# Will this change to a Trainium2 kernel pass its check?

The kernel runs 3 model parts in a row (bitnet, griffin, tinyllama) on the 8 cores of one Trainium2 chip. It is written with Tile and Bass and kept as a source tree under src/, which a build step joins into one file. The check builds it, runs it in the instruction-level simulator with the race detector on, and compares the outputs with a reference. The source before the change passes.

## The change

~~~diff
--- a/src/banks.py
+++ b/src/banks.py
@@ -35,6 +35,6 @@
     "shared": (6,),
     "y2": (2,),
     "tangle": (2,),
-    "warm": (3, 0, 0, 0, 2, 3),
+    "warm": (3, 1, 0, 0, 0, 2, 3),
 }
 
--- a/src/bitnet/layer.py
+++ b/src/bitnet/layer.py
@@ -67,14 +67,15 @@
     return chunks
 def feed_forward(k, x1, handover, meanwhile):
     w = k.stream
-    rest = ffn.rest_weights(k, w["b_wg"], w["b_wu"])
-    meanwhile()
     hidden = [k.tile(f"b_hid{i}") for i in range(4)]
-    ffn.clear_rests(k, hidden)
-    keep_warm(k, 2.5)
     with exchange(k, hidden) as ex:
+        rest = ffn.rest_weights(k, w["b_wg"], w["b_wu"])
+        meanwhile()
+        ffn.clear_rests(k, hidden)
+        keep_warm(k, 2.5)
         rstd = Rstd(k, "b_n2", handover.rows, D, power=1)
         ffn.up(k, ex, hidden, handover.chunks, rstd, w["b_wg"], w["b_wu"], rest)
+    keep_warm(k, 3.0)
     w.window(IN_DOWN, hidden[1][:, 0, :])
     handover, shared = HandOver(k, ("g_sq", "g_x", "g_row", "g_rows"), 2), Shared(k, hidden, x1[2])
     for n in range(3):
--- a/src/griffin/layer.py
+++ b/src/griffin/layer.py
@@ -9,7 +9,7 @@
 def run(k, y0, handover, rates, conv, last_output, send_next):
     w, x = k.stream, [y0[:, i, :] for i in range(2)]
     u, z = ([k.tile(f"g_{n}{i}") for i in range(2)] for n in "uz")
-    keep_warm(k, 2.5)
+    keep_warm(k, 4.0)
     for tiles, engine in ((range(10), "dve"), (range(10, 16), "act")):
         branches.gain_weights(k, w["g_wu"], tiles, engine)
     branches.gain_weights(k, w["g_wy"], range(8), "act")
@@ -24,7 +24,7 @@
         gates.recurrence(k, ex, z, u, w["g_wr"], w["g_wi"], own_u, side, rates)
     w.window(IN_OUT, z[0][:, 0, 0, :])
     last_output.turn(1)
-    keep_warm(k, 2.0)
+    keep_warm(k, 5.0)
     handover = HandOver(k, ("g_sq1_", "g_x1g", "g_row1", "g_rows1"), 2)
     with exchange(k, handover.outs) as ex:
         x1 = ffn.output_projection(k, ex, handover, z, w["g_wo"], x)
@@ -34,9 +34,9 @@
     with exchange(k, hidden) as ex:
         started = ffn.start_up(k, handover.chunks, Rstd(k, "g_n2", handover.rows, D), w["g_wg"], w["g_wup"])
         ffn.finish_up(k, ex, hidden, handover.chunks, started, w["g_wup"])
-    w.window(IN_PROJECT, hidden[2][:, 0, 0, :])
+    w.window(IN_PROJECT, hidden[1][:, 0, 0, :])
     gathered = k.tile("t_x")
-    keep_warm(k, 3.0)
+    keep_warm(k, 5.0)
     with exchange(k, [gathered]) as ex:
         y = ffn.down(k, hidden, w["g_wd"], x1)
         send_next(ex, gathered, y)
~~~

## Review

The diff moves the call of ffn.rest_weights, meanwhile, clear_rests and keep_warm into the exchange block of feed_forward and retimes several keep_warm calls. Starting from that hunk in src/bitnet/layer.py: which calls stand around it?

~~~text
$ cat -n src/bitnet/layer.py | sed -n '1,80p'
1	from src.bitnet import angles, attend, embed, ffn, qkv, wo
2	from src.bitnet.config import D, SCALE
3	from src.bitnet.shared import Shared
4	from src.bitnet.weights import load_last_head
5	from src.common.base import OP
6	from src.common.consts import Consts
7	from src.common.exchange import exchange
8	from src.common.handover import HandOver
9	from src.common.kernel import Rank
10	from src.common.norms import Rstd
11	from src.common.warm import keep_warm, prepare
12	from src.windows import AFTER_MIX, IN_BRANCHES, IN_DOWN, IN_UP, START
13	def load(k, after_input):
14	    x, gain = embed.load_input(k)
15	    after_input()
16	    k.rank = Rank(k.nc.sync)
17	    k.stream.window(START)
18	    k.rank_dve = Rank(k.nc.vector)
19	    k.consts = Consts(k)
20	    mask = attend.make_mask(k)
21	    prepare(k)
22	    table = angles.load_angles(k)
23	    k.last_head = load_last_head(k)
24	    angles.double(k, table)
25	    return x, gain, table, mask
26	def turned_input(k, x, gain):
27	    k.sums = k.tile("b_ss")
28	    embed.squares(k, x, 0, "act")
29	    embed.squares(k, x, 1, "dve")
30	    hT = embed.turn_input(k, x, gain)
31	    embed.squares(k, x, 2, "act")
32	    return hT, embed.norm(k)
33	def pair_keys_values(k, hT, rstd, table):
34	    w, vT = k.stream, k.tile("b_vT")
35	    rope = qkv.Rope(k, 0, "b_kT0", qkv.project_all(k, "kv", hT, w["b_wk"]))
36	    k.nc.scalar.copy(vT[:], qkv.project_all(k, "kv", hT, w["b_wv"]))
37	    k.scaled_sign = k.tile("b_scaled_sign")
38	    k.nc.vector.tensor_scalar(k.scaled_sign[:], k.consts.sign[:], SCALE**0.5, None, op0=OP.mult)
39	    tables = angles.turn_angles(k, table, embed.spread_norm(k, rstd))
40	    return tables, rope.finish(tables), qkv.turn_values(k, 0, vT, rstd)
41	def attention(k, hT, rstd, table, mask):
42	    w, last, chunks = k.stream, [k.tile(f"b_{n}4T") for n in "kv"], [k.tile(f"b_mix{i}") for i in range(3)]
43	    with exchange(k, [*last, *chunks], 4) as ex:
44	        tables, keys, values = pair_keys_values(k, hT, rstd, table)
45	        half_tables, k.mask, half = angles.half_tables(k, tables), attend.half_mask(k, mask), k.tile("b_hT_half")
46	        embed.take_half(k, half[:], hT)
47	        rope0 = qkv.query(k, 0, hT, w["b_wq"])
48	        share = qkv.project_all(k, "kv", hT, k.last_head, slice(0, 2 * qkv.KV_SHARE))
49	        query0 = rope0.finish(tables, k.nc.vector)
50	        qkv.send_last_head(k, ex, share, last)
51	        rows0 = attend.Rows(k, 0, attend.scores(k, 0, query0, keys))
52	        rope1 = qkv.query(k, 1, hT, w["b_wq"])
53	        rows0 = rows0.normalized()
54	        query1 = rope1.finish(tables)
55	        turned0 = attend.turn(k, 0, rows0)
56	        rope2 = qkv.query(k, 2, half, w["b_wq"])
57	        ex.gather(chunks[0][:], attend.mix(k, 0, turned0, values)[:])
58	        rows1 = attend.Rows(k, 1, attend.scores(k, 1, query1, keys))
59	        query2 = rope2.finish(half_tables)
60	        last_keys = qkv.Rope(k, 1, "b_kT1", last[0], in_psum=False).finish(tables)
61	        turned1 = attend.turn(k, 1, rows1.normalized())
62	        ex.gather(chunks[1][:], attend.mix(k, 1, turned1, values)[:])
63	        rows2 = attend.Rows(k, 2, attend.scores(k, 2, query2, last_keys))
64	        last_values = qkv.turn_values(k, 1, last[1], rstd)
65	        turned2 = attend.turn(k, 2, rows2.normalized())
66	        ex.gather(chunks[2][:].rearrange("p a (b t) -> p (a b) t", b=2), attend.mix(k, 2, turned2, last_values)[:])
67	    return chunks
68	def feed_forward(k, x1, handover, meanwhile):
69	    w = k.stream
70	    rest = ffn.rest_weights(k, w["b_wg"], w["b_wu"])
71	    meanwhile()
72	    hidden = [k.tile(f"b_hid{i}") for i in range(4)]
73	    ffn.clear_rests(k, hidden)
74	    keep_warm(k, 2.5)
75	    with exchange(k, hidden) as ex:
76	        rstd = Rstd(k, "b_n2", handover.rows, D, power=1)
77	        ffn.up(k, ex, hidden, handover.chunks, rstd, w["b_wg"], w["b_wu"], rest)
78	    w.window(IN_DOWN, hidden[1][:, 0, :])
79	    handover, shared = HandOver(k, ("g_sq", "g_x", "g_row", "g_rows"), 2), Shared(k, hidden, x1[2])
80	    for n in range(3):
~~~

The lines showed that feed_forward opens exchange on the four hidden tiles after clear_rests, and that window(IN_DOWN) follows the block. The change puts clear_rests on the same tiles inside exchange, imported at line 7 from src.common.exchange. What does entering that block do to the tiles?

~~~text
$ cat -n src/common/exchange.py | sed -n '1,80p'
1	from contextlib import contextmanager
2	from concourse.replica_groups import get_cc_xor_peer_info
3	from concourse import mybir
4	from src.common.base import GROUP, RANKS
5	GATHER = "R p c -> S p R c"
6	GATHER_ROWS = "R p c -> S (R p) c"
7	SENDS = "sends"
8	def merged(view, kept):
9	    if len(view.shape) <= kept + 1:
10	        return view
11	    first, last = ["abc"[:kept], "xyz"[: len(view.shape) - kept]]
12	    return view.rearrange(f"{' '.join(first)} {' '.join(last)} -> {' '.join(first)} ({' '.join(last)})")
13	class Exchange:
14	    def __init__(self, k, cc):
15	        self.k, self.cc, self.used = k, cc, 0
16	    def _next(self):
17	        self.used += 1
18	        return self.cc.sems[self.used - 1]
19	    def gather(self, dst, src, pattern=GATHER):
20	        self.gather_all([(dst, src)], pattern)
21	    def gather_all(self, pairs, pattern=GATHER):
22	        sem, inc = self._next(), 0
23	        if pattern == GATHER:
24	            pairs = [(merged(dst, 2), merged(src, 1)) for dst, src in pairs]
25	        for dst, src in pairs:
26	            inc += self.cc.remote_dma_broadcast_einops(dst, src, remote_sem=sem, repeat=pattern)
27	            self.k.tc.add_to_no_dep_group(SENDS, self.cc.last_trigger.ins)
28	        self.cc.wait_inc(sem, inc, acquire=[dst for dst, _ in pairs])
29	    def to_first(self, whole, pairs):
30	        sem, pool = self._next(), [mybir.EngineType.Pool]
31	        for arm in self.k.tc.SwitchCoreId(pool):
32	            rank = arm.logical % RANKS
33	            if rank:
34	                to = get_cc_xor_peer_info(arm.logical, rank, node_id_4=arm.node_id_4)
35	                for slot, source in pairs:
36	                    self.cc.remote_dma(
37	                        slot(rank),
38	                        source,
39	                        remote_sem=sem,
40	                        pid=to.peer_pid,
41	                        routing_id=to.peer_routing_id,
42	                        dma_engine_mask=to.peer_dma_mask,
43	                    )
44	            else:
45	                self.cc.wait_entry_barrier(synchronizes=[whole])
46	                peers = (get_cc_xor_peer_info(arm.logical + r, r, node_id_4=arm.node_id_4) for r in range(1, RANKS))
47	                engines = sum(bin(peer.peer_dma_mask).count("1") for peer in peers)
48	                self.cc.wait_inc(sem, engines * len(pairs), acquire=[whole])
49	def reads_gathered(k, inst):
50	    k.tc.declare_no_dep(inst.ins, group=SENDS, reason="the arrivals cover the data")
51	    return inst
52	@contextmanager
53	def exchange(k, outs, gathers=None, stream=None):
54	    if stream is None:
55	        k.exchanges += 1
56	        stream = "ab"[k.exchanges % 2]
57	    with k.tc.collective(replica_groups=GROUP, shared_outs=[o[:] for o in outs], sems=gathers or len(outs), stream=stream) as cc:
58	        yield Exchange(k, cc)
~~~

The first lines of layer.py named ffn.rest_weights, clear_rests and up but did not show their bodies or what meanwhile is. From the diff's calls into src/bitnet/ffn.py: which engine writes which rows of the hidden tiles in clear_rests, and what does up send into them?

~~~text
$ cat -n src/bitnet/ffn.py | sed -n '1,80p'
1	from src.bitnet.config import OWN_HIDDEN, REST, REST_AT, REST_ROWS, T, hidden_chunks, model_chunks
2	from src.bitnet.wo import COLUMNS
3	from src.common.base import AF, OP, P
4	from src.common.gated import Job, run
5	from src.common.linear import Output
6	from src.common.stream import Weight
7	MAIN = 256
8	def rest_weights(k, wg, wu):
9	    tiles = [k.tile(f"b_wr_{i}") for i in range(5)]
10	    for tile, gate, lift in zip(tiles, wg.tiles, wu.tiles):
11	        k.nc.gpsimd.memset(tile[:, :, REST:REST_AT], 0.0)
12	        for at, source in ((0, gate), (REST_AT, lift)):
13	            k.nc.gpsimd.tensor_copy(tile[:, :, at : at + REST], source[:, :, OWN_HIDDEN - REST :])
14	    return Weight(tiles, 4)
15	def clear_rests(k, gathered):
16	    k.nc.vector.memset(gathered[3][32:REST_AT], 0.0)
17	def activate(r3):
18	    def steps(s, job, ready):
19	        nc, (a, b, c), n = s.k.nc, job.scratch, job.result.shape[0]
20	        if n == P:
21	            relu = s.signal(nc.scalar.activation(a[:], job.gate, AF.Relu), "act")
22	            s.wait(nc.scalar, relu)
23	            s.wait(nc.vector, s.signal(nc.scalar.activation(b[:], a[:], AF.Square), "act"))
24	            scaled = s.signal(nc.vector.tensor_tensor(c[:], b[:], r3[:], op=OP.mult), "dve")
25	            lift = job.lift
26	        else:
27	            s.wait(nc.scalar, *ready)
28	            copied = s.signal(nc.scalar.copy(a[:n], job.lift), "act")
29	            s.wait(nc.vector, *ready)
30	            once = s.signal(nc.vector.scalar_tensor_tensor(b[:n], job.gate, 0.0, r3[:n], op0=OP.max, op1=OP.mult), "dve")
31	            s.wait(nc.vector, once)
32	            scaled = s.signal(nc.vector.scalar_tensor_tensor(c[:n], job.gate, 0.0, b[:n], op0=OP.max, op1=OP.mult), "dve")
33	            lift, ready = a[:n], [copied]
34	        s.wait(nc.vector, *ready, scaled)
35	        return s.signal(nc.vector.tensor_tensor(job.result, lift, c[:n], op=OP.mult), "dve")
36	    return steps
37	def up(k, ex, gathered, chunks, rstd, wg, wu, wr):
38	    sources = model_chunks(chunks)
39	    every = [s for chunk in sources for s in chunk]
40	    banks = [k.arena.bank("gu") for _ in range(6)]
41	    gates, lifts = ([Output(banks[at + i][:, 0:T], w, slice(i, 3 * P, 3)) for i in range(3)] for at, w in ((0, wg), (3, wu)))
42	    for n, chunk in enumerate(sources):
43	        for gate in gates:
44	            gate.add(k, chunk, n == 2)
45	    rstd.totals()
46	    lifts[0].add(k, every[:16], False)
47	    r3 = rstd.spread()
48	    lifts[0].add(k, every[16:], True)
49	    mine = [k.tile(f"b_hid_mine{i}") for i in range(4)]
50	    scratch = [[k.tile(f"b_h_{n}{i}") for n in "abc"] for i in range(4)]
51	    jobs = [
52	        Job(gates[i].view, lifts[i], every if i else None, scratch[i], mine[i][:], mine[i], [banks[i], banks[3 + i]])
53	        for i in range(3)
54	    ]
55	    bank = k.arena.bank("rest")
56	    last = Output(bank[:REST_ROWS, 0:T], wr, slice(0, REST_ROWS))
57	    rest, lift = mine[3][:REST], last.view[REST_AT:REST_ROWS]
58	    jobs.append(Job(last.view[0:REST], last, every, scratch[3], rest, mine[3], [bank], lift))
59	    run(k, "b_up", jobs, activate(r3), [*wu.tiles, *wr.tiles, *chunks, r3])
60	    for out, source in zip(gathered[:3], mine):
61	        ex.gather(out[:], source[:])
62	    ex.gather_all([(gathered[3][0:REST, 1:9, :], rest), (gathered[3][REST_AT:REST_ROWS, 0:8, :], rest)])
63	def down(k, chunks, weights, x1, done):
64	    main, tail = k.tile("b_y_main_mine"), k.tile("b_y_tail_mine")
65	    outputs = [Output(k.arena.bank("down")[:, 0:T], weights, c) for c in COLUMNS[:2]]
66	    sources = hidden_chunks(chunks)
67	    for n in range(3):
68	        for out in outputs:
69	            out.add(k, sources[n], False)
70	    for i, out in enumerate(outputs):
71	        out.add(k, sources[3], True)
72	        k.nc.vector.tensor_tensor(main[:, i, :], out.view[:, 0:MAIN], x1[i][:, 0:MAIN], op=OP.add)
73	        done(i, main)
74	    for i, out in enumerate(outputs):
75	        k.nc.vector.tensor_tensor(tail[:, i, :], out.view[:, MAIN:], x1[i][:, MAIN:], op=OP.add)
76	    return main, tail
~~~

exchange.py lines 52-58 pass the hidden tiles as shared_outs to tc.collective; ffn.py line 16 memsets rows 32 to REST_AT of gathered[3] on the vector engine, and line 62 sends peers' rows 0:REST and REST_AT:REST_ROWS into that tile. What are REST, REST_AT and REST_ROWS, so do the memset rows meet the arriving rows?

~~~text
$ grep -rnE 'REST\b|REST_AT|REST_ROWS|OWN_HIDDEN|b_hid|b_wr_|rest_weights|clear_rests' src
src/griffin/config.py:5:OWN_HIDDEN = 512
src/griffin/config.py:8:HIDDEN_COLUMNS = [slice(i, OWN_HIDDEN, 4) for i in range(4)]
src/griffin/plan.py:4:from src.griffin.config import OWN, OWN_HIDDEN, T
src/griffin/plan.py:12:    *weight_plan("g_wg", 16, OWN_HIDDEN, 4, 4, 9),
src/griffin/plan.py:13:    *weight_plan("g_wup", 16, OWN_HIDDEN, 4, 5, 9),
src/bitnet/config.py:12:OWN_HIDDEN = 432
src/bitnet/config.py:13:REST = 48
src/bitnet/config.py:14:REST_AT = 64
src/bitnet/config.py:15:REST_ROWS = REST_AT + REST
src/bitnet/config.py:22:    return [*full, [(24 + a, chunks[3][:REST_ROWS, 2 * a + 1, :]) for a in range(4)]]
src/bitnet/layer.py:70:    rest = ffn.rest_weights(k, w["b_wg"], w["b_wu"])
src/bitnet/layer.py:72:    hidden = [k.tile(f"b_hid{i}") for i in range(4)]
src/bitnet/layer.py:73:    ffn.clear_rests(k, hidden)
src/bitnet/shared.py:1:from src.bitnet.config import HALF, HALF_TOKENS, REST_ROWS, hidden_chunks
src/bitnet/shared.py:10:        k, half, chunk = self.k, self.k.tile(f"b_hidh{n}")[:], self.chunks[n][:]
src/bitnet/shared.py:12:            half, chunk = half[:REST_ROWS], chunk[:REST_ROWS, 1:9, :].rearrange("p (a b) t -> p a b t", b=2)[:, :, 0, :]
src/bitnet/plan.py:1:from src.bitnet.config import HALF, KV_SHARE, OWN, OWN_HIDDEN, REST_ROWS, T, TILES
src/bitnet/plan.py:8:    *[(f"b_wg_{i}", [P, 4, OWN_HIDDEN], BF, 0, 4) for i in range(5)],
src/bitnet/plan.py:9:    *[(f"b_wu_{i}", [P, 4, OWN_HIDDEN], BF, 0, 4) for i in range(5)],
src/bitnet/plan.py:10:    *[(f"b_wr_{i}", [P, 4, REST_ROWS], BF, 3, 4) for i in range(5)],
src/bitnet/plan.py:66:    *[(f"b_hid_mine{i}", [P, T], BF, 4, 5) for i in range(4)],
src/bitnet/plan.py:67:    *[(f"b_hid{i}", [P, 8, T], BF, 4, 5) for i in THREE],
src/bitnet/plan.py:68:    ("b_hid3", [P, 9, T], BF, 4, 5),
src/bitnet/plan.py:69:    *[(f"b_hidh{i}", [P, 8, HALF], BF, 5, 13) for i in THREE],
src/bitnet/plan.py:70:    ("b_hidh3", [P, 4, HALF], BF, 5, 13),
src/bitnet/weights.py:1:from src.bitnet.config import KV_SHARE, OWN_HIDDEN, REST, REST_AT, SHARED, TILES, TWO
src/bitnet/weights.py:34:                    rows = w.rearrange("(r q) c -> r q c", q=OWN_HIDDEN)[:, 0 : 3 * P, :]
src/bitnet/weights.py:38:            k.nc.gpsimd.memset(tile[32:REST_AT], 0.0)
src/bitnet/weights.py:42:                    rows = w.rearrange("(a b q) c -> b q a c", b=2, q=OWN_HIDDEN)[b, 3 * P :]
src/bitnet/weights.py:43:                    out.append((tile[b * REST_AT : b * REST_AT + REST, :, at : at + w.shape[1]], rows))
src/bitnet/ffn.py:1:from src.bitnet.config import OWN_HIDDEN, REST, REST_AT, REST_ROWS, T, hidden_chunks, model_chunks
src/bitnet/ffn.py:8:def rest_weights(k, wg, wu):
src/bitnet/ffn.py:9:    tiles = [k.tile(f"b_wr_{i}") for i in range(5)]
src/bitnet/ffn.py:11:        k.nc.gpsimd.memset(tile[:, :, REST:REST_AT], 0.0)
src/bitnet/ffn.py:12:        for at, source in ((0, gate), (REST_AT, lift)):
src/bitnet/ffn.py:13:            k.nc.gpsimd.tensor_copy(tile[:, :, at : at + REST], source[:, :, OWN_HIDDEN - REST :])
src/bitnet/ffn.py:15:def clear_rests(k, gathered):
src/bitnet/ffn.py:16:    k.nc.vector.memset(gathered[3][32:REST_AT], 0.0)
src/bitnet/ffn.py:49:    mine = [k.tile(f"b_hid_mine{i}") for i in range(4)]
src/bitnet/ffn.py:56:    last = Output(bank[:REST_ROWS, 0:T], wr, slice(0, REST_ROWS))
(43 lines in all)
~~~

exchange.py line 57 calls tc.collective with shared_outs, and those lines did not show when peers may write into a shared output. From that call: where in the library is collective defined, and where are shared_outs and the entry barrier handled?

~~~text
$ grep -rnE 'shared_outs|def collective|entry_barrier' lib/concourse
(library or docs, not printed)
~~~

src/bitnet/config.py lines 13-15 give REST 48, REST_AT 64 and REST_ROWS 112, so the memset of rows 32 to 63 meets the arriving rows 0 to 47 at rows 32 to 47. The lib grep pointed to lib/concourse/kernels/custom_comms/integration.py line 7088 for collective. Where in that file are shared_outs and its entry barrier emitted?

~~~text
$ grep -rnE 'shared_outs|entry_barrier|alloc_barrier|entry_inc|barrier_inc' lib/concourse/kernels/custom_comms/integration.py
(library or docs, not printed)
~~~

The same lib grep pointed to lib/concourse/tile.py lines 692 to 1120, where the handle's broadcast calls _entry_barrier_wait_once. Where does that handle wait for the entry barrier?

~~~text
$ cat -n lib/concourse/tile.py | sed -n '880,959p'
(library or docs, not printed)
~~~

integration.py showed no shared_outs at all, and tile.py lines 895-959 showed dma_start calling _entry_barrier_wait_once, but not what the entry signals. So the entry lies elsewhere in tile.py: where does that file signal readiness for shared_outs?

~~~text
$ grep -rnE 'def collective|shared_outs|_hold_writers|alloc_barrier|releases=|ready|synchronizes=' lib/concourse/tile.py
(library or docs, not printed)
~~~

That grep pointed to tile.py lines 605-692, the description of the collective's ready signal. Rows 32 to 47 of gathered[3] are the candidate for a data race. Which uses of a shared output does the ready signal wait for?

~~~text
$ cat -n lib/concourse/tile.py | sed -n '600,679p'
(library or docs, not printed)
~~~

Lines 605-629 put the ready signal on Pool and leave data readiness to wait_inc, but did not state which accesses the signal waits for. From the class TileCollectiveContext at line 603: where in lib/concourse is that context made, and which nearby lines hand shared outputs to the ready signal?

~~~text
$ grep -rnE 'TileCollectiveContext\(|def _?(open_)?collective\w*\(|release=\[?\*?.*shared|shared_outs: |barrier_signals ?=|\*shared_outs|in shared_outs' lib/concourse
(library or docs, not printed)
~~~

The grep pointed to tile.py lines 2429-2527, where shared_outs join shared_aps and are named as release on entry, and to line 2559 for closing. Does the ready signal release only accesses traced before the block, or is a write traced inside also held back from the arrivals?

~~~text
$ cat -n lib/concourse/tile.py | sed -n '2466,2545p'
(library or docs, not printed)
~~~

Lines 2482-2506 release shared_aps at the entry signal, traced before the yield, and show nothing holding arrivals for a later write. From the diff's meanwhile, keep_warm and exchange names: which lines open an exchange, and which sites take the bank list warm?

~~~text
$ grep -rnE 'feed_forward|meanwhile|keep_warm|with exchange\(|"warm"|bank\("(gu|down|warm|rest)|def (bank|load_input|prepare)' src
src/griffin/gates.py:5:def prepare(k):
src/griffin/layer.py:5:from src.common.warm import keep_warm
src/griffin/layer.py:12:    keep_warm(k, 2.5)
src/griffin/layer.py:16:    with exchange(k, u) as ex:
src/griffin/layer.py:21:    with exchange(k, [*z, last_output.tails]) as ex:
src/griffin/layer.py:27:    keep_warm(k, 2.0)
src/griffin/layer.py:29:    with exchange(k, handover.outs) as ex:
src/griffin/layer.py:33:    keep_warm(k, 3.0)
src/griffin/layer.py:34:    with exchange(k, hidden) as ex:
src/griffin/layer.py:39:    keep_warm(k, 3.0)
src/griffin/layer.py:40:    with exchange(k, [gathered]) as ex:
src/griffin/ffn.py:29:    banks = [k.arena.bank("gu") for _ in range(6)]
src/griffin/branches.py:4:def prepare(k):
src/schedule.py:11:from src.common.warm import keep_warm
src/schedule.py:45:        keep_warm(k, 5.0)
src/banks.py:38:    "warm": (3, 0, 0, 0, 2, 3),
src/common/warm.py:5:def prepare(k):
src/common/warm.py:8:def keep_warm(k, microseconds: float):
src/common/warm.py:9:    ps = k.arena.bank("warm")
src/common/arena.py:35:    def bank(self, name: str, dtype=F32):
src/tinyllama/layer.py:7:    with exchange(k, [mixed, *outs, every]) as ex:
src/tinyllama/qkv.py:38:def queries_key_value(k, x, weights, angles, meanwhile):
src/tinyllama/qkv.py:44:    ps, done = project(k, x, weights["t_wq"], "tq"), meanwhile()
src/bitnet/layer.py:11:from src.common.warm import keep_warm, prepare
src/bitnet/layer.py:43:    with exchange(k, [*last, *chunks], 4) as ex:
src/bitnet/layer.py:68:def feed_forward(k, x1, handover, meanwhile):
src/bitnet/layer.py:71:    meanwhile()
src/bitnet/layer.py:74:    keep_warm(k, 2.5)
src/bitnet/layer.py:75:    with exchange(k, hidden) as ex:
src/bitnet/layer.py:82:    with exchange(k, handover.outs) as ex:
src/bitnet/layer.py:91:def run(k, after_input, meanwhile):
src/bitnet/layer.py:101:    with exchange(k, handover.outs) as ex:
src/bitnet/layer.py:104:    return feed_forward(k, x1, handover, meanwhile)
src/bitnet/ffn.py:40:    banks = [k.arena.bank("gu") for _ in range(6)]
src/bitnet/ffn.py:55:    bank = k.arena.bank("rest")
src/bitnet/ffn.py:65:    outputs = [Output(k.arena.bank("down")[:, 0:T], weights, c) for c in COLUMNS[:2]]
src/bitnet/embed.py:6:def load_input(k):
~~~

The grep showed no exchange line naming meanwhile's body, so a nested exchange stays open; it did show six old keep_warm sites (schedule.py 45, bitnet/layer.py 74, griffin/layer.py 12, 27, 33, 39), matching six old warm banks, so seven now match seven. The question for the check: does the memset of rows 32 to 63 of b_hid3 race with arrivals in rows 32 to 47?

## Verdict

1. The change opens exchange(k, hidden) before rest_weights, meanwhile, clear_rests and keep_warm, adds one keep_warm with one bank entry, lengthens others, and moves the IN_PROJECT window from hidden[2] to hidden[1].
2. clear_rests (ffn.py 16) memsets rows 32 to 63 of b_hid3 on the vector engine. The gather at ffn.py 62 lets peers write rows 0 to 47, slots 1 to 8 of that tile (REST is 48, config.py 13). Rows 32 to 47 are written by both.
3. Before, the memset was traced ahead of the entry signal, whose release names shared_outs (tile.py 2429, 2487), so peers heard the signal after the memset.
4. Now the signal is traced on entry, at high priority (2481), ahead of the memset. Peers may send once they hear it, and no line read orders the memset before their sends. This core's own wait_inc (exchange.py 28) covers later reads and writes, not the peers' writes.
5. Seven keep_warm sites against seven entries closes the count. The safety of bank 1 in the new place, what meanwhile opens, earlier allocation of the hidden tiles and the earlier window were not read to the end and remain open.
6. The unordered memset weighs most: the arrivals and the local write of rows 32 to 47 likely show as a data race.

Forecast: data race.

## The check

~~~text
tile_stack_bitnet_griffin_tinyllama.py: 51 modules, 1856 lines
E   concourse.bass_interp.WorkerRaceCondition: Worker process crashed during simulation: 1 (exit code 1), 3 (exit code -15), 7 (exit code 1), 8 (exit code 1)
E   Worker 1 raised bass_rust.RaceCondition: Multi-core race on b_hid3_939: prior op issued by core 0, current op issued by core 7 (detected on core 0)
E   WRITE(b_hid3_939) without proper synchronization with prior op WRITE(b_hid3_939) which is core 0 DVE instruction #100, but this WRITE is only synchronized with core 0 DVE instructions through #88.
E   Prior Instruction I-984 : DVE Memset wait:S[DMAHOSTGEN3_88]>=48 out=[dt.uint32@b_hid3_939_set+46080:[[1440, 32], [1, 1440]]] mode=Const constant=0  update:S[DVE_88]++1 layer=timed_kernel
E   Current Instruction I-1222 :  PL RemoteDMABroadcastHostgenTriggerAnt wait:S[Activation_88]>=49 out=[dt.bfloat16@b_hid3_939_set+320:[[2880, 48], [1, 2560]]] in=[dt.bfloat16@b_hid_mine3_1102_set:[[320, 48], [1, 320]]] contiguous_bytes=640 remote_sem=128 remote_sem_name=collective_3_88 local_sem_update=SyncUpdate(sync_type='semaphore', id=158, ant_name='DMAHOSTGEN3_88', update_mode='sem-add-imm', update_value=16, update_reg=None) src_stride_d=0 src_stride_i=262144 src_stride_j=0 dst_stride_s=640 dst_stride_i=262144 dst_stride_j=0 dim_i=48 dim_j=1 dst_shared=False cce=0 cce_dtype=0 replica_group_size=8 port_peer_only=False  layer=timed_kernel
E   Prior WRITE AP: PhysicalAccessPattern(ap=[[1440, 32], [1, 1440]], offset=46080, dtype=dt.uint32, dynamic_ap_info=None, memref='b_hid3_939', memsetref='b_hid3_939_set', shape_register=None, bass_ap=None)
E   Current WRITE AP: PhysicalAccessPattern(ap=[[2880, 48], [1, 320]], offset=2560, dtype=dt.bfloat16, dynamic_ap_info=None, memref='b_hid3_939', memsetref='b_hid3_939_set', shape_register=None, bass_ap=None)
E   Shadow view of prior WRITE:807
E   Shadow view of current WRITE:1064
E   Prior Instruction Traceback:
E     File "test_sim_stack_bitnet_griffin_tinyllama.py", line 1161, in test_tile_stack_bitnet_griffin_tinyllama
E       _rtest()
E     File "test_sim_stack_bitnet_griffin_tinyllama.py", line 867, in test_tile_stack_bitnet_griffin_tinyllama
E       _ret = tile_stack_bitnet_griffin_tinyllama_kernel(tc, ins, outs)
E     File "src/main.py:5, in tile_stack_bitnet_griffin_tinyllama_kernel
E       schedule__run(tc, ins, outs)
E     File "src/schedule.py:54, in schedule__run
E       schedule__layers(k)
E     File "src/schedule.py:33, in schedule__layers
E       y0, tail, handover, shared = bitnet_layer__run(k, after_input, before_up)
E     File "src/bitnet/layer.py:105, in bitnet_layer__run
E       return bitnet_layer__feed_forward(k, x1, handover, meanwhile)
E     File "src/bitnet/layer.py:74, in bitnet_layer__feed_forward
E       bitnet_ffn__clear_rests(k, hidden)
E     File "src/bitnet/ffn.py:16, in bitnet_ffn__clear_rests
E       k.nc.vector.memset(gathered[3][32:bitnet_config__REST_AT], 0.0)
E   Current Instruction Traceback:
E     File "test_sim_stack_bitnet_griffin_tinyllama.py", line 1161, in test_tile_stack_bitnet_griffin_tinyllama
E       _rtest()
E     File "test_sim_stack_bitnet_griffin_tinyllama.py", line 867, in test_tile_stack_bitnet_griffin_tinyllama
E       _ret = tile_stack_bitnet_griffin_tinyllama_kernel(tc, ins, outs)
E     File "src/main.py:5, in tile_stack_bitnet_griffin_tinyllama_kernel
E       schedule__run(tc, ins, outs)
E     File "src/schedule.py:54, in schedule__run
E       schedule__layers(k)
E     File "src/schedule.py:33, in schedule__layers
E       y0, tail, handover, shared = bitnet_layer__run(k, after_input, before_up)
E     File "src/bitnet/layer.py:105, in bitnet_layer__run
E       return bitnet_layer__feed_forward(k, x1, handover, meanwhile)
E     File "src/bitnet/layer.py:77, in bitnet_layer__feed_forward
...
E       trigger = self.tc.nc.gpsimd.remote_dma_broadcast_einops(
E     File "concourse/bass.py", line 830, in remote_dma_broadcast_einops
E   (The other workers' errors are in this exception's `raised`, and on stderr.)
1 failed
~~~

## Finding the cause

The output answered yes: the DVE memset from ffn.py line 16 races with core 7's broadcast into rows 0 to 47 of b_hid3. The traceback names before_up in src/schedule.py line 33 as meanwhile. What does before_up do, and does it open an exchange?

~~~text
$ grep -rnE . src/schedule.py
1:from src.banks import BANKS
2:from src.bitnet import layer as bitnet
3:from src.bitnet import result as out0
4:from src.bitnet import weights as bitnet_weights
5:from src.bitnet.plan import PLAN as BITNET
6:from src.common import consts, vectors, warm
7:from src.common.arena import Arena
8:from src.common.kernel import Kernel
9:from src.common.outputs import store_on_first
10:from src.common.stream import Stream, landed_plan
11:from src.common.warm import keep_warm
12:from src.griffin import branches, gates
13:from src.griffin import layer as griffin
14:from src.griffin import result as out1
15:from src.griffin import weights as griffin_weights
16:from src.griffin.plan import PLAN as GRIFFIN
17:from src.inputs import VECTOR_ROWS, load_vectors
18:from src.tinyllama import angles, cache, qkv
19:from src.tinyllama import layer as tinyllama
20:from src.tinyllama import weights as tinyllama_weights
21:from src.tinyllama.plan import PLAN as TINYLLAMA
22:from src.windows import LANDED, WINDOWS
23:PLAN = [*consts.PLAN, *warm.PLAN, *landed_plan(LANDED), *vectors.plan(VECTOR_ROWS), *BITNET, *GRIFFIN, *TINYLLAMA]
24:LOADS = [*bitnet_weights.LOADS, *griffin_weights.LOADS, *tinyllama_weights.LOADS]
25:def layers(k):
26:    made = {}
27:    def after_input():
28:        k.vectors = load_vectors(k)
29:        made["angles"] = angles.load(k)
30:    def before_up():
31:        made["rates"], made["conv"] = gates.prepare(k), branches.prepare(k)
32:        made["angles"] = angles.spread(k, made["angles"])
33:    y0, tail, handover, shared = bitnet.run(k, after_input, before_up)
34:    output0, all1, all_shared = out0.Output(k, tail, handover.chunks), k.tile("g_y_all"), k.tile("b_y_shared")
35:    blocks = cache.query_blocks(k)
36:    send_x3 = lambda ex, gathered, y: qkv.send(k, ex, gathered, y)
37:    y1, x3 = griffin.run(k, y0, handover, made["rates"], made["conv"], output0, send_x3)
38:    turned = out1.turn_output(k, y1)
39:    def other_outputs(ex):
40:        out1.send(k, ex, all1, turned)
(54 lines in all)
~~~

The traceback places clear_rests at line 74 of the changed src/bitnet/layer.py and up at line 77, inside the exchange block. Which exact lines stand in feed_forward now, so that clear_rests can be put ahead of the entry signal while rest_weights, meanwhile and keep_warm stay inside?

~~~text
$ cat -n src/bitnet/layer.py | sed -n '66,106p'
66	        ex.gather(chunks[2][:].rearrange("p a (b t) -> p (a b) t", b=2), attend.mix(k, 2, turned2, last_values)[:])
67	    return chunks
68	def feed_forward(k, x1, handover, meanwhile):
69	    w = k.stream
70	    hidden = [k.tile(f"b_hid{i}") for i in range(4)]
71	    with exchange(k, hidden) as ex:
72	        rest = ffn.rest_weights(k, w["b_wg"], w["b_wu"])
73	        meanwhile()
74	        ffn.clear_rests(k, hidden)
75	        keep_warm(k, 2.5)
76	        rstd = Rstd(k, "b_n2", handover.rows, D, power=1)
77	        ffn.up(k, ex, hidden, handover.chunks, rstd, w["b_wg"], w["b_wu"], rest)
78	    keep_warm(k, 3.0)
79	    w.window(IN_DOWN, hidden[1][:, 0, :])
80	    handover, shared = HandOver(k, ("g_sq", "g_x", "g_row", "g_rows"), 2), Shared(k, hidden, x1[2])
81	    for n in range(3):
82	        shared.take(n)
83	    with exchange(k, handover.outs) as ex:
84	        def done(i, y):
85	            ex.gather(handover.chunks[i][:], y[:, i, :])
86	            handover.square(i, y[:, i, :])
87	        y, tail = ffn.down(k, hidden, w["b_wd"], x1, done)
88	        handover.send_squares(ex)
89	    shared.take(3)
90	    w.window(IN_BRANCHES, handover.chunks[0][:, 0, 0, :])
91	    return y, tail, handover, shared
92	def run(k, after_input, meanwhile):
93	    x, gain, table, mask = load(k, after_input)
94	    own = embed.load_own_input(k)
95	    k.vectors.load_cut(k)
96	    hT, rstd = turned_input(k, x, gain)
97	    chunks = attention(k, hT, rstd, table, mask)
98	    k.stream.window(AFTER_MIX, sent="b_mix_mine1")
99	    xT = embed.turn_own_input(k, *own)
100	    k.vectors.turn(k)
101	    handover = HandOver(k, ("b_sq", "b_x1g", "b_row", "b_rows"), 3)
102	    with exchange(k, handover.outs) as ex:
103	        x1 = wo.output_projection(k, ex, handover, chunks, k.stream["b_wo"], xT)
104	    k.stream.window(IN_UP, handover.chunks[0][:, 0, :])
105	    return feed_forward(k, x1, handover, meanwhile)
~~~

schedule.py lines 30-32 show before_up calling gates.prepare, branches.prepare and angles.spread, with no exchange in those three lines; their bodies, and so their engines and tiles, were not shown. layer.py lines 70-77 show the memset traced behind the entry. Does tracing only clear_rests ahead of the entry clear the race and let the kernel pass?

The message names a write-write race on b_hid3: core 0's DVE Memset (ffn.py line 16, rows 32 to 63) against core 7's broadcast with 48 rows, which is the gather of rows 0 to REST at ffn.py line 62. Rows 32 to 47 belong to both. The entry signal of exchange releases accesses to shared_outs when the block opens (tile.py lines 2429 and 2487). The change moved ffn.clear_rests to layer.py line 74, behind the entry at line 71, so the signal no longer covers the memset. Core 7 is synchronized with core 0's DVE through instruction 88, while the memset is instruction 100. Tracing the memset between the allocation and the entry puts it back under the signal; the other moved calls can stay inside the block.

~~~diff
--- a/src/bitnet/layer.py
+++ b/src/bitnet/layer.py
@@ -68,10 +68,10 @@
 def feed_forward(k, x1, handover, meanwhile):
     w = k.stream
     hidden = [k.tile(f"b_hid{i}") for i in range(4)]
+    ffn.clear_rests(k, hidden)
     with exchange(k, hidden) as ex:
         rest = ffn.rest_weights(k, w["b_wg"], w["b_wu"])
         meanwhile()
-        ffn.clear_rests(k, hidden)
         keep_warm(k, 2.5)
         rstd = Rstd(k, "b_n2", handover.rows, D, power=1)
         ffn.up(k, ex, hidden, handover.chunks, rstd, w["b_wg"], w["b_wu"], rest)
~~~

The race on b_hid3 should be gone, because the ready signal again waits for the memset. The kernel likely passes; the bank 1 entry for the new keep_warm and the earlier IN_PROJECT window were not traced to the end and are the remaining doubts.

~~~text
tile_stack_bitnet_griffin_tinyllama.py: 51 modules, 1856 lines
Relative error of output 0 in the simulator: 5.014e-03
Relative error of output 1 in the simulator: 6.482e-03
Relative error of output 2 in the simulator: 6.534e-03
1 passed
~~~

The fix was run again with one part left out at a time (lines of the changed kernel):
- src/bitnet/layer.py:71: needed; without it: E   concourse.bass_interp.WorkerFailure: Worker process crashed during simulation: 2 (exit code 1), 4 (exit code 1), 7 (exit code 1)
- src/bitnet/layer.py:74: needed; without it: E   concourse.bass_interp.WorkerRaceCondition: Worker process crashed during simulation: 1 (exit code 1), 2 (exit code 1), 3 (exit code 1), 4 (exit code 1), 6 (exit code 1), 8 (exit code 1)

## Why

In src/bitnet/ffn.py, line 16 zeroes rows 32 to 63 of b_hid3 and line 62 gathers peers' data into rows 0 to 47, so rows 32 to 47 have two writers. The change traced the memset inside the exchange block, which takes b_hid3 among its shared_outs (src/common/exchange.py, line 57). The race detector named core 0's DVE Memset, instruction 100, against core 7's broadcast, synchronized with that DVE through instruction 88. Tracing clear_rests ahead of the block, with the other moved calls still inside, passed. Keeping the second memset inside as well gave WorkerRaceCondition; its printed line names no tile. With neither memset the run ended in WorkerFailure, cause not printed.

In these runs, the memset of b_hid3 inside its exchange block came with a race, and with the memset only ahead of that block the check passed.

Read before the verdict: src/bitnet/layer.py:1-80, src/common/exchange.py:1-80, src/bitnet/ffn.py:1-80, lib/concourse/tile.py:880-959, lib/concourse/tile.py:600-679, lib/concourse/tile.py:2466-2545.
